# Will this change to a Trainium2 kernel pass its check?

The kernel runs 3 model parts in a row (w2v, aftf, olmo1) on the 8 cores of one Trainium2 chip. It is written with Tile and Bass and kept as a source tree under src/, which a build step joins into one file. The check builds it, runs it in the instruction-level simulator with the race detector on, and compares the outputs with a reference. The source before the change passes.

## The change

~~~diff
--- a/src/aftf/mix.py
+++ b/src/aftf/mix.py
@@ -24,12 +24,13 @@
     for r in range(4):
         step = nc.tensor.matmul(K.A.bank(bank)[:, 128 * r : 512], lhsT=src[:, r, :], rhs=K.A["nearT"][:, columns(r)], start=r == 0, stop=r == 3, skip_group_check=True)
     return s.pe.tick(step)
-def run(K):
+def run(K, loads=()):
     nc, a = K.nc, K.A
     vec, m = a["vec2"], a["negmax"]
     heT, hvT, sig, heN, hvN, rden = (a[n] for n in ("heT", "hvT", "sig", "heN", "hvN", "rden"))
     with section(K, "mix") as s:
         k, full = project(K, s, 0, "wk2", a["bkrow"][:, :])
+        K.stream.put(K, s, loads, full)
         s.dve.wait(full)
         top = s.dve.tick(nc.vector.tensor_reduce(out=m[:, 4:5], in_=k, axis=AX.X, op=ALU.max, negate=True))
         s.act.wait(top)
@@ -43,14 +44,13 @@
         gate = s.act.tick(nc.scalar.activation(out=sig[:, :], in_=q, func=ACTF.Sigmoid, bias=vec[:, BQ : BQ + 1], scale=1.0))
         hv = flip(K, s, a.half(0)[:, 0:512], hvT, hvN, both)
         s.dve.wait(weigh(K, s, 4, heN, he))
-        part = s.dve.tick(nc.vector.reciprocal(rden[:, :], a.bank(4)))
+        s.dve.wait(s.dve.tick(nc.vector.reciprocal(rden[:, :], a.bank(4))), gate)
+        part = s.dve.tick(nc.vector.tensor_tensor(out=rden[:, :], in0=rden[:, :], in1=sig[:, :], op=ALU.mult))
         s.dve.wait(weigh(K, s, 5, hvN, hv), part)
-        part = s.dve.tick(nc.vector.tensor_tensor(out=rden[:, :], in0=rden[:, :], in1=a.bank(5), op=ALU.mult))
-        s.dve.wait(part, gate)
         dst = a["mix2_s"][:, :, :].rearrange("p s (h i) -> p h s i", h=2)
         for h in range(2):
             two = lambda t: t[:, 256 * h : 256 * h + 256].rearrange("p (s i) -> p s i", i=32)
-            step = nc.vector.tensor_tensor(out=dst[:, h], in0=two(rden), in1=two(sig), op=ALU.mult)
+            step = nc.vector.tensor_tensor(out=dst[:, h], in0=two(rden), in1=two(a.bank(5)), op=ALU.mult)
         s.dve.tick(step)
         s.last(s.pe, a["x1_d"], a["wk2"], a["wv2"], a["wq2"], a["bkrow"], a["ones"], a["ident"], a["nearT"])
         s.last(s.dve, heT, hvT, sig, heN, hvN, rden, a["mix2_s"], vec, m, *a.pair[0:3])
--- a/src/common/exchange.py
+++ b/src/common/exchange.py
@@ -10,16 +10,19 @@
         K.round = (cc, iter(cc.sems))
         yield
         assert next(K.round[1], None) is None, "the round has transfers left"
-def send(K, dst, src, **how):
+def send(K, dst, src, later, **how):
     cc, sems = K.round
     arrived = next(sems)
     with K.nc.named_scope("send_" + src.tensor.name):
         inc = cc.remote_dma_broadcast_einops(dst, src, remote_sem=arrived, **how)
+        if later:
+            return lambda: cc.wait_inc(arrived, inc, acquire=[dst], block_collective=True)
         cc.wait_inc(arrived, inc, acquire=[dst])
-def gather(K, dst, src):
-    send(K, dst, src, repeat="R p c -> S p R c")
-def scatter(K, dst, src):
-    send(K, dst, src, rearrange="R p S c -> S p R c")
+def gather(K, dst, src, later=False):
+    flat = src if len(src.shape) == 2 else src.rearrange("p k t -> p (k t)")
+    return send(K, dst, flat, later, repeat="R p c -> S p R c")
+def scatter(K, dst, src, later=False):
+    return send(K, dst, src, later, rearrange="R p S c -> S p R c")
 def to_root(K, dst, parts):
     cc, sems = K.round
     arrived = next(sems)
--- a/src/common/mlp.py
+++ b/src/common/mlp.py
@@ -49,7 +49,7 @@
     with section(K, f"mlp_{p.hid}_{len(ups)}{len(downs)}") as s:
         banks = Banks(K, s)
         if beside:
-            beside.into(s)
+            beside.into(s, (4,))
         for other, steps in ((None, up(K, s, p, banks, ups)), (beside, down(K, s, p, banks, downs))):
             for _ in steps:
                 if banks.i == 1:
--- a/src/common/project.py
+++ b/src/common/project.py
@@ -1,6 +1,6 @@
 from src.common import norms
 from src.common.section import section
-from src.common.types import ALU
+from src.common.types import ACTF, ALU
 def matmuls(K, p):
     nc, a, T = K.nc, K.A, p.T
     mix, w = a[p.mix], a[p.w]
@@ -28,16 +28,23 @@
         s.last(s.pool, x, a[p.scratch], a["power"], a[p.after])
 def columns(K, p):
     nc, a, T = K.nc, K.A, p.T
-    z, h, vec, ps = a[p.z], a[p.h], a[p.vec], a.half(p.bank + 2)
+    z, h, vec = a[p.z], a[p.h], a[p.vec]
     with section(K, "columns_" + p.h) as s:
-        for k in range(8):
-            x = z[p.at : p.at + T, :].rearrange("p (f k) -> p f k", k=8)[:, :, k]
-            step = nc.tensor.transpose(ps[:, T * k : T * k + T], x, a["ident"][p.at : p.at + T, p.at : p.at + T])
-        s.dve.wait(s.pe.tick(step))
-        for k in range(8):
-            s1, s2 = vec[:, p.gain + k : p.gain + k + 1], vec[:, p.bias + k : p.bias + k + 1]
-            step = nc.vector.tensor_scalar(out=h[:, k, :], in0=ps[:, T * k : T * k + T], scalar1=s1, scalar2=s2, op0=ALU.mult, op1=ALU.add)
-        s.dve.tick(step)
+        for half, clock in enumerate((s.dve, s.act)):
+            ps = a.half(p.bank + 2 + half)
+            for k in range(4):
+                x = z[p.at : p.at + T, :].rearrange("p (f k) -> p f k", k=8)[:, :, 4 * half + k]
+                step = nc.tensor.transpose(ps[:, T * k : T * k + T], x, a["ident"][p.at : p.at + T, p.at : p.at + T])
+            clock.wait(s.pe.tick(step))
+            for k in range(4):
+                c = 4 * half + k
+                g, b = vec[:, p.gain + c : p.gain + c + 1], vec[:, p.bias + c : p.bias + c + 1]
+                out, in_ = h[:, c, :], ps[:, T * k : T * k + T]
+                if half:
+                    step = nc.scalar.activation(out=out, in_=in_, func=ACTF.Identity, bias=b, scale=g)
+                else:
+                    step = nc.vector.tensor_scalar(out=out, in0=in_, scalar1=g, scalar2=b, op0=ALU.mult, op1=ALU.add)
+            clock.tick(step)
+            s.last(clock, h, vec, a.pair[p.bank // 2 + 1])
         s.last(s.pe, z, a["ident"])
-        s.last(s.dve, h, vec, a.pair[p.bank // 2 + 1])
 
--- a/src/common/stream.py
+++ b/src/common/stream.py
@@ -1,5 +1,5 @@
 from src.common.section import section, whole
-RING = 4
+RING = 8
 class Stream:
     def __init__(self, tc):
         self.ring = [tc.alloc_semaphore(f"load{i}") for i in range(RING)]
--- a/src/olmo1/gateup.py
+++ b/src/olmo1/gateup.py
@@ -1,6 +1,6 @@
 from src.common.section import section
 from src.common.types import ACTF, ALU
-def quarter(K, q):
+def quarter(K, q, loads=()):
     nc, a = K.nc, K.A
     z, hid = a["z3_d"], a[f"hid3_s{q}"]
     names = (f"gate{q}", f"upw{q}")
@@ -12,6 +12,8 @@
                     lhsT = a[w][:, c // 8, c % 8, 128 * j : 128 * j + 128]
                     step = nc.tensor.matmul(ps[:, i, 0:256], lhsT=lhsT, rhs=z[:, :, 32 * c : 32 * c + 32], start=c == 0, stop=c == 15)
                 full = s.pe.tick(step)
+                if s.pe.n == 1:
+                    K.stream.put(K, s, loads, full)
                 if i == 0:
                     s.act.wait(full)
                     ready = s.act.tick(nc.scalar.activation(out=sg[:, :], in_=ps[:, 0, 0:256], func=ACTF.Silu))
--- a/src/olmo1/plan.py
+++ b/src/olmo1/plan.py
@@ -1,11 +1,11 @@
 from src.common.types import BF16, F32
 KB = 1024
-GATE_AT = (0, 46, 86, 70)
-DOWN_AT = (26, 34, 181, 143)
+GATE_AT = (0, 46, 86, 26)
+DOWN_AT = (70, 78, 181, 143)
 PLAN = {
-    **{f"gate{i}": (GATE_AT[i] * KB, (128, 2, 8, 256), BF16, (2, 2, 12, 13)[i], 16) for i in range(4)},
-    **{f"upw{i}": (GATE_AT[i] * KB + 8 * KB, (128, 2, 8, 256), BF16, (2, 2, 12, 13)[i], 16) for i in range(4)},
-    **{f"dn{i}": (DOWN_AT[i] * KB, (128, 8, 2, 256), BF16, (15, 15, 14, 14)[i], 17) for i in range(4)},
+    **{f"gate{i}": (GATE_AT[i] * KB, (128, 2, 8, 256), BF16, (2, 2, 12, 15)[i], 16) for i in range(4)},
+    **{f"upw{i}": (GATE_AT[i] * KB + 8 * KB, (128, 2, 8, 256), BF16, (2, 2, 12, 15)[i], 16) for i in range(4)},
+    **{f"dn{i}": (DOWN_AT[i] * KB, (128, 8, 2, 256), BF16, (13, 13, 14, 14)[i], 17) for i in range(4)},
     "z3_s": (67 * KB, (128, 16, 32), BF16, 15, 16),
     "z3_d": (135 * KB, (128, 8, 512), BF16, 11, 16),
     "sel": (44 * KB, (32, 224), BF16, 14, 17),
--- a/src/schedule.py
+++ b/src/schedule.py
@@ -25,21 +25,17 @@
     A, B, (C, D), P = GROUP["A"], GROUP["B"], aftf_groups.STRIPES, aftf_groups.PROJECT
     load_(K, "first", load.first(K))
     load.vectors(K)
-    load.biases(K)
-    load_(K, "heads", aftf_load.positions(K) + load.heads(K))
+    load_(K, "heads", load.heads(K) + aftf_load.positions(K) + load.kept(K))
     consts.make(K)
-    with exchange.round_of(K, 7, "h0_d0", "h0_d1", "mixA_d", "mixB_d", "hA_d", "pA_d0", "pA_d1"):
-        w2v_enter.run(K, 0)
+    with exchange.round_of(K, 6, "h0_1", "mixA_d", "mixB_d", "hA_d", "pA_d0", "pA_d1"):
         load.cast(K, 0, 16)
-        for b in range(2):
-            project.columns(K, w2v_enter.COLUMNS[b])
-            gather_rows(K, f"h0_d{b}", f"h0_s{b}")
-            if b == 0:
-                w2v_enter.run(K, 1)
+        w2v_enter.run(K)
+        gather(K, "h0_1", "h0_s")
+        load.biases(K)
         load.cast(K, 16, 39)
+        qkv.run(K, 0)
+        near.run(K)
         load.residual(K)
-        near.run(K)
-        qkv.run(K, 0)
         qkv.run(K, 1, load.second(K) + aftf_load.early(K))
         aftf_load.vectors(K)
         olmo1_load.vectors(K)
@@ -51,14 +47,14 @@
         project.matmuls(K, A)
         project.norm(K, A)
         project.columns(K, A)
-        gather_rows(K, "hA_d", "hA_s")
-        attend.steps(K, both, 5)
+        gather(K, "hA_d", "hA_s")
+        attend.steps(K, both, 6)
         mlp.run(K, A, range(4), loads=olmo1_load.gate_up(K, 0) + olmo1_load.gate_up(K, 1))
         mlp.run(K, A, downs=range(4), beside=both)
+        scatter(K, "mixB_d", "mixB_s")
         scatter(K, "pA_d0", "pA_s0")
         mlp.run(K, A, downs=range(4, 8))
         scatter(K, "pA_d1", "pA_s1")
-        scatter(K, "mixB_d", "mixB_s")
         aftf_load.cast(K)
         olmo1_load.cast(K)
     with exchange.round_of(K, 5, "x1_d", "hB_d", "mix2_d", "h2_d0", "h2_d1"):
@@ -66,12 +62,12 @@
         enter.run(K, a["yA"])
         project.matmuls(K, B)
         project.columns(K, aftf_groups.ENTER)
-        gather_rows(K, "x1_d", "x1_s")
+        x1 = gather(K, "x1_d", "x1_s", later=True)
         project.norm(K, B)
         project.columns(K, B)
-        gather_rows(K, "hB_d", "hB_s")
-        load_(K, "aftf_late", aftf_load.late(K))
-        mix.run(K)
+        x1()
+        gather(K, "hB_d", "hB_s")
+        mix.run(K, aftf_load.late(K))
         scatter(K, "mix2_d", "mix2_s")
         mlp.run(K, B, range(3))
         project.matmuls(K, P)
@@ -79,10 +75,10 @@
         mlp.run(K, B, (3,))
         for p in (C, D):
             project.columns(K, p)
-            gather_rows(K, p.hd, p.h)
+            gather(K, p.hd, p.h)
         mlp.run(K, B, downs=(0, 1, 2, 3))
     with exchange.round_of(K, 8, "y0_root", "p2_0_d0", "p2_0_d1", "p2_1_d0", "p2_1_d1", "pB_d0", "pB_d1", "z3_d"):
-        mlp.run(K, C, range(4), range(4), loads=olmo1_load.gate_up(K, 3))
+        mlp.run(K, C, range(4), range(4), loads=olmo1_load.down(K, 0) + olmo1_load.down(K, 1))
         scatter(K, "p2_0_d0", "p2_0_s0")
         mlp.run(K, C, downs=range(4, 8))
         scatter(K, "p2_0_d1", "p2_0_s1")
@@ -91,25 +87,24 @@
         olmo1_enter.run(K, a["y2"])
         mlp.run(K, B, downs=(4, 5))
         olmo1_enter.columns(K)
-        exchange.gather(K, a["z3_d"][:, :, :], a["z3_s"][:, :, :].rearrange("p c t -> p (c t)"))
+        z3 = gather(K, "z3_d", "z3_s", later=True)
         mlp.run(K, B, downs=(6, 7))
-        scatter(K, "pB_d0", "pB_s0")
-        scatter(K, "pB_d1", "pB_s1")
-        mlp.run(K, D, downs=range(8), loads=olmo1_load.gate_up(K, 2))
-        scatter(K, "p2_1_d0", "p2_1_s0")
-        scatter(K, "p2_1_d1", "p2_1_s1")
+        mlp.run(K, D, downs=range(8))
+        z3()
+        for name in ("pB_{}0", "pB_{}1", "p2_1_{}0", "p2_1_{}1"):
+            scatter(K, name.format("d"), name.format("s"))
+        gateup.quarter(K, 0, olmo1_load.gate_up(K, 2) + olmo1_load.gate_up(K, 3))
         stores.send_stripes(K, a["y0_root"], w2v.A.stripes, a["yA"])
-        gateup.quarter(K, 0)
         finish.run(K, B)
         finish.run(K, D)
     with exchange.round_of(K, 9, "y0_root", "y1_root", "res3", "hid3_d0", "hid3_d1", "hid3_d2", "hid3_d3", "y2_root0", "y2_root1"):
         scatter(K, "res3", "y2c")
         down.selector(K)
-        load_(K, "olmo1_4", olmo1_load.down(K, 0) + olmo1_load.down(K, 1) + olmo1_load.down(K, 2) + olmo1_load.down(K, 3))
+        load_(K, "olmo1_4", olmo1_load.down(K, 2) + olmo1_load.down(K, 3))
         for q in range(4):
             if q:
                 gateup.quarter(K, q)
-            exchange.gather(K, a[f"hid3_d{q}"][:, :, :], a[f"hid3_s{q}"][:, :, :].rearrange("p j t -> p (j t)"))
+            gather(K, f"hid3_d{q}", f"hid3_s{q}")
             if q == 1:
                 stores.send_stripes(K, a["y0_root"], w2v.B.stripes, a["yB"])
                 stores.send_stripes(K, a["y1_root"], ((0, 1), (256, 1)), a["y2"])
@@ -120,8 +115,8 @@
             stores.send_columns(K, a[f"y2_root{i}"], a[f"y3_{i}"])
     for i in range(2):
         stores.store(K, 2, a[f"y2_root{i}"], 128 * i)
-def gather_rows(K, dst, src):
-    exchange.gather(K, K.A[dst][:, :, :], K.A[src][:, :, :].rearrange("p k t -> p (k t)"))
+def gather(K, dst, src, later=False):
+    return exchange.gather(K, K.A[dst][:, :, :], K.A[src][:, :, :], later)
 def scatter(K, dst, src):
     exchange.scatter(K, K.A[dst][:, :, :], K.A[src][:, :, :])
 
--- a/src/w2v/attend.py
+++ b/src/w2v/attend.py
@@ -15,19 +15,21 @@
         self.K, self.s, self.i = K, None, 0
         self.todo = [u for g in groups for b in range(2) for u in units(g, b)]
         self.exps, self.scaled, self.flipped, self.copied, self.mixed = [], [], [], [], []
-    def into(self, s):
-        self.s = s
-        return self
+    def into(self, s, flips):
+        assert len(self.flipped) == len(self.copied) or self.flipped[-1][1] in flips, "transposes wait in a bank that is given up"
+        self.s, self.flips = s, flips
     def ends(self, i):
         return 0 <= i < len(self.todo) and (i + 1 == len(self.todo) or self.todo[i + 1][:2] != self.todo[i][:2])
     def step(self):
         K, s, i, n = self.K, self.s, self.i, len(self.todo)
         if 0 <= i - 4 < n:
-            self.copied.append(copy(K, s, self.todo[i - 4], i - 4, self.flipped[i - 4]))
+            self.copied.append(copy(K, s, self.todo[i - 4], i - 4, *self.flipped[i - 4]))
         if i < n:
-            self.exps.append(weigh(K, s, self.todo[i], i, self.exps[-2:-1], self.flipped[i - 4 : i - 3]))
+            self.exps.append(weigh(K, s, self.todo[i], i, self.exps[-2:-1], [m for m, _ in self.flipped[i - 4 : i - 3]]))
         if 0 <= i - 3 < n:
-            self.flipped.append(flip(K, s, i - 3, self.scaled[i - 3], self.copied[-1:]))
+            n_free = len(self.flips) - 1
+            bank = self.flips[(i - 3) % len(self.flips)]
+            self.flipped.append(flip(K, s, i - 3, bank, self.scaled[i - 3], self.copied[-1 - n_free : -n_free or None]))
         if 0 <= i - 1 < n:
             self.scaled.append(scale(K, s, i - 1, self.exps[i - 1]))
         if self.ends(i - 4):
@@ -59,23 +61,23 @@
     s.dve.wait(s.dve.tick(nc.vector.reciprocal(st[:, 2:3], st[:, 1:2])))
     s.last(s.dve, p, att)
     return s.dve.tick(nc.vector.tensor_scalar(out=p[:, :], in0=p[:, :], scalar1=st[:, 2:3], scalar2=None, op0=ALU.mult))
-def flip(K, s, i, ready, bank_free):
-    nc, p, ps = K.nc, K.A[f"p{i % 4}"], K.A.half(4)
+def flip(K, s, i, bank, ready, bank_free):
+    nc, p, ps = K.nc, K.A[f"p{i % 4}"], K.A.half(bank)
     s.pe.wait(ready, *bank_free)
     for r in range(5):
         step = nc.tensor.transpose(ps[:, 128 * r : 128 * r + 128], p[:, 128 * r : 128 * r + 128], K.A["ident"][:, :])
-    s.last(s.pe, p, K.A["ident"], K.A.pair[2])
-    return s.pe.tick(step)
-def copy(K, s, unit, i, ready):
+    s.last(s.pe, p, K.A["ident"], K.A.pair[bank // 2])
+    return s.pe.tick(step), bank
+def copy(K, s, unit, i, ready, bank):
     nc, a = K.nc, K.A
     _, b, e, _, c = unit
-    cols = a.half(4)[:, 0:640].rearrange("p (r t) -> p r t", r=5)
+    cols = a.half(bank)[:, 0:640].rearrange("p (r t) -> p r t", r=5)
     clock, put = (s.dve, nc.vector.tensor_copy) if i % 4 == 3 else (s.act, nc.scalar.copy)
     clock.wait(ready)
     for e1 in (0, 1) if e is None else (e,):
         pT, n = a[f"pT{2 * b + e1}"], 64 if e is None else 128
         step = put(pT[:, :, c : c + n], cols[:, :, 64 * e1 : 64 * e1 + 64] if e is None else cols)
-        s.last(clock, pT, a.pair[2])
+        s.last(clock, pT, a.pair[bank // 2])
     return clock.tick(step)
 def mix(K, s, g, b, ready, bank_free):
     nc, a, n = K.nc, K.A, g.spans[b][1]
@@ -93,7 +95,7 @@
     return s.dve.tick(step)
 def steps(K, attend, n):
     with section(K, f"attend{attend.i}") as s:
-        attend.into(s)
+        attend.into(s, (4, 6))
         for _ in range(n):
             attend.step()
 
--- a/src/w2v/enter.py
+++ b/src/w2v/enter.py
@@ -1,16 +1,61 @@
-from types import SimpleNamespace
 from src.common import norms
 from src.common.section import section
-from src.w2v.config import EPS
+from src.common.types import ACTF, ALU
+from src.w2v.config import BLOCK, EPS
 from src.w2v.load import BA, GA
-COLUMNS = [SimpleNamespace(T=80, at=0, z=f"xe{b}", h=f"h0_s{b}", vec="vec1", gain=GA, bias=BA, bank=2 * b) for b in range(2)]
-def run(K, b):
+TILES, ROWS = 5, 80
+def run(K):
     nc, a = K.nc, K.A
-    x, sc = a[f"xe{b}"], a["st1"][0:80, b, :]
-    with section(K, f"enter_w2v{b}") as s:
-        ready = norms.mean_var(s, nc, sc, norms.stats(s, nc, x, sc))
-        s.dve.wait(norms.rstd(s, nc, sc, EPS, a["power"][0:80, 0:1], ready))
-        s.dve.tick(norms.normalize(nc, x[:, :], x[:, :], sc))
-        s.last(s.dve, x, a["st1"])
-        s.last(s.pool, a["power"])
+    with section(K, "enter_w2v") as s:
+        seen = [stats(K, s, t) for t in range(2)]
+        rows = norms.stats(s, nc, a["xe1"], a["st1"][0:ROWS, TILES, :])
+        z = [normalize(K, s, t, seen[t]) for t in range(2)]
+        seen.append(stats(K, s, 2))
+        row_columns(K, s, rows, lambda: seen.append(stats(K, s, 3)))
+        seen.append(stats(K, s, 4))
+        z += [normalize(K, s, t, seen[t]) for t in range(2, TILES)]
+        flip(K, s, z)
+        s.last(s.pe, a["ident"], a["xe1"], *(a[f"xt{t}"] for t in range(TILES)))
+        s.last(s.pool, a["st1"], a["power"])
+        for e in (s.act, s.dve):
+            s.last(e, a["h0_0"], a["h0_s"], a["vec1"], a["st1"], a.pair[0], a.pair[1])
+def stats(K, s, t):
+    return norms.stats(s, K.nc, K.A[f"xt{t}"], K.A["st1"][:, t, :])
+def normalize(K, s, t, ready):
+    nc, x, sc = K.nc, K.A[f"xt{t}"][:, :], K.A["st1"][:, t, :]
+    ready = norms.rstd(s, nc, sc, EPS, K.A["power"][:, 0:1], norms.mean_var(s, nc, sc, ready))
+    s.act.wait(norms.shift(s, nc, sc, ready))
+    return s.act.tick(nc.scalar.activation(out=x, in_=x, func=ACTF.Identity, bias=sc[:, 14:15], scale=sc[:, 1:2]))
+def empty(K, s, clock, out, in_, k, full):
+    nc, vec = K.nc, K.A["vec1"]
+    g, b = vec[:, GA + k : GA + k + 1], vec[:, BA + k : BA + k + 1]
+    clock.wait(full)
+    if clock is s.act:
+        return s.act.tick(nc.scalar.activation(out=out, in_=in_, func=ACTF.Identity, bias=b, scale=g))
+    return s.dve.tick(nc.vector.tensor_scalar(out=out, in0=in_, scalar1=g, scalar2=b, op0=ALU.mult, op1=ALU.add))
+def row_columns(K, s, ready, between):
+    nc, a, sc = K.nc, K.A, K.A["st1"][0:ROWS, TILES, :]
+    x = a["xe1"]
+    ready = norms.rstd(s, nc, sc, EPS, a["power"][0:ROWS, 0:1], norms.mean_var(s, nc, sc, ready))
+    s.dve.wait(ready)
+    s.pe.wait(s.dve.tick(norms.normalize(nc, x[:, :], x[:, :], sc)))
+    between()
+    for half, clock in enumerate((s.act, s.dve)):
+        ps = a.half(2 + half)
+        for k in range(4):
+            c = x[:, :].rearrange("p (f k) -> p f k", k=8)[:, :, 4 * half + k]
+            step = nc.tensor.transpose(ps[:, ROWS * k : ROWS * k + ROWS], c, a["ident"][0:ROWS, 0:ROWS])
+        full = s.pe.tick(step)
+        for k in range(4):
+            empty(K, s, clock, a["h0_s"][:, 4 * half + k, :], ps[:, ROWS * k : ROWS * k + ROWS], 4 * half + k, full)
+def flip(K, s, z):
+    nc, a, emptied = K.nc, K.A, []
+    s.pe.wait(*z)
+    for k in range(8):
+        ps = a.half(k % 2)[:, 0:BLOCK]
+        s.pe.wait(*emptied[k - 2 : k - 1])
+        for t in range(TILES):
+            x = a[f"xt{t}"][:, :].rearrange("p (f k) -> p f k", k=8)[:, :, k]
+            step = nc.tensor.transpose(ps[:, 128 * t : 128 * t + 128], x, a["ident"][:, :])
+        emptied.append(empty(K, s, (s.act, s.dve)[k % 2], a["h0_0"][:, k, :], ps, k, s.pe.tick(step)))
 
--- a/src/w2v/load.py
+++ b/src/w2v/load.py
@@ -4,15 +4,16 @@
 from src.w2v.config import A, B, rows
 GA, BA, BQ, BK, BV, GM, BM, BUP = 0, 8, 16, 17, 18, 19, 27, 35
 def first(K):
-    x, out = K.ins["w2v_x"], []
-    for b in range(2):
-        t = K.A[f"xe{b}"]
-        out.append((t, t[0:64, :], x[bass.ds(K.rank * 64 + 640 * b, 64), :]))
-        out.append((t, t[64:80, :], x[bass.ds(K.rank * 16 + 640 * b + 512, 16), :]))
+    x, xe, xt = K.ins["w2v_x"], K.A["xe1"], [K.A[f"xt{t}"] for t in range(5)]
+    tiles = [(xt[t], xt[t][:, :], x[128 * t : 128 * t + 128, :]) for t in range(5)]
+    rest = [(xe, xe[0:64, :], x[bass.ds(K.rank * 64 + 640, 64), :]), (xe, xe[64:80, :], x[bass.ds(K.rank * 16 + 1152, 16), :])]
+    return tiles[:2] + rest + tiles[2:]
+def kept(K):
+    out = []
     for g in (A, B):
         t = K.A[f"x{g.name}b"]
         for h, (start, step) in enumerate(g.stripes):
-            out.append((t, t[32 * h : 32 * h + 32, :], rows(x, start, step, K.rank * 32, 32)))
+            out.append((t, t[32 * h : 32 * h + 32, :], rows(K.ins["w2v_x"], start, step, K.rank * 32, 32)))
     return out
 def heads(K):
     return [folded(K, f"w{n}1", "w2v_w_" + n) for n in "vkq"]
--- a/src/w2v/plan.py
+++ b/src/w2v/plan.py
@@ -1,9 +1,11 @@
 from src.common.types import BF16, F32
 KB = 1024
 PLAN = {
-    **{f"xe{b}": ((46 + 2 * b) * KB, (80, 1024), BF16, 0, 0) for b in range(2)},
-    **{f"h0_s{b}": (50 * KB + 1280 * b, (128, 8, 80), BF16, 0, 1) for b in range(2)},
-    **{f"h0_d{b}": (10 * KB * b, (128, 8, 640), BF16, 0, 1) for b in range(2)},
+    **{f"xt{t}": ((46 + 2 * t) * KB, (128, 1024), BF16, 0, 0) for t in range(5)},
+    "xe1": (56 * KB, (80, 1024), BF16, 0, 0),
+    "h0_s": (58 * KB, (128, 8, 80), BF16, 0, 1),
+    "h0_0": (0, (128, 8, 640), BF16, 0, 1),
+    "h0_1": (10 * KB, (128, 8, 640), BF16, 0, 1),
     "wq1": (121 * KB, (128, 8, 128), BF16, 0, 1),
     "wk1": (123 * KB, (128, 8, 128), BF16, 0, 1),
     "wv1": (125 * KB, (128, 8, 128), BF16, 0, 1),
@@ -44,7 +46,7 @@
     "vec1": (197 * KB, (128, 40), F32, 0, 13),
     "bo1": (66 * KB, (96, 1024), BF16, 0, 1),
     "bd1": (68 * KB, (96, 1024), BF16, 0, 13),
-    "st1": (62 * KB + 512, (128, 2, 16), F32, 0, 1),
+    "st1": (62 * KB + 512, (128, 6, 16), F32, 0, 1),
     "stg1": (197 * KB + 768, (128, 2, 16), F32, 4, 13),
     "att1": (63 * KB, (128, 20, 4), F32, 2, 6),
     "zg": (64 * KB, (96, 1024), BF16, 4, 7),
--- a/src/w2v/qkv.py
+++ b/src/w2v/qkv.py
@@ -2,30 +2,33 @@
 from src.common.types import ACTF, ALU
 from src.w2v.config import BLOCK
 from src.w2v.load import BK, BQ, BV
-def parts(h, k):
+def parts(K, b, k):
+    h = K.A[f"h0_{b}"]
+    if b == 0:
+        return h[:, k, 0:512], h[:, k, 512:640]
     return h[:, :, 80 * k : 80 * k + 64], h[:, :, 80 * k + 64 : 80 * k + 80]
 def run(K, b, loads=()):
     nc, a = K.nc, K.A
-    h, vec, kT, v = a[f"h0_d{b}"], a["vec1"], a["kT"], a["v"]
+    vec, kT, v = a["vec1"], a["kT"], a["v"]
     with section(K, f"qkv{b}") as s:
-        vT = biased(K, s, a["vT"], 0, a.pair[0], BV, s.pe.tick(columns(K, a.pair[0], "wv1", h)))
+        vT = biased(K, s, a["vT"], 0, a.pair[0], BV, s.pe.tick(columns(K, a.pair[0], "wv1", b)))
         K.stream.put(K, s, loads, vT)
-        biased(K, s, kT, BLOCK * b, a.pair[1], BK, s.pe.tick(columns(K, a.pair[1], "wk1", h)))
-        queries(K, s, b, s.pe.tick(columns(K, a.pair[2], "wq1", h)))
+        biased(K, s, kT, BLOCK * b, a.pair[1], BK, s.pe.tick(columns(K, a.pair[1], "wk1", b)))
+        queries(K, s, b, s.pe.tick(columns(K, a.pair[2], "wq1", b)))
         s.pe.wait(vT)
         ps = a.half(6)[:, 0:640]
         for t in range(5):
             step = nc.tensor.transpose(ps[:, 128 * t : 128 * t + 128], a["vT"][:, 128 * t : 128 * t + 128], a["ident"][:, :])
         s.act.wait(s.pe.tick(step))
         s.act.tick(nc.scalar.copy(v[:, 5 * b : 5 * b + 5, :], ps.rearrange("p (t f) -> p t f", t=5)))
-        s.last(s.pe, h, a["wk1"], a["wq1"], a["wv1"], a["vT"], a["ident"])
+        s.last(s.pe, a[f"h0_{b}"], a["wk1"], a["wq1"], a["wv1"], a["vT"], a["ident"])
         s.last(s.act, kT, v, vec, a.pair[0], a.pair[1], a.pair[3])
         s.last(s.dve, a["qA"], a["qB"], vec, a.pair[2])
-def columns(K, ps, w, h):
+def columns(K, ps, w, b):
     nc, a = K.nc, K.A
     for half, n in ((0, 512), (1, 128)):
         for k in range(8):
-            step = nc.tensor.matmul(ps[:, half, 0:n], lhsT=a[w][:, k, :], rhs=parts(h, k)[half], start=k == 0, stop=k == 7)
+            step = nc.tensor.matmul(ps[:, half, 0:n], lhsT=a[w][:, k, :], rhs=parts(K, b, k)[half], start=k == 0, stop=k == 7)
     return step
 def biased(K, s, out, c0, ps, bias, full):
     s.act.wait(full)
~~~

## Review

The diff raises RING in src/common/stream.py from 4 to 8 and adds K.stream.put calls inside gateup.quarter and mix.run. This look asks how put orders a load against earlier users of its bytes, how the ring semaphores are counted, and what the done wait is.

~~~text
$ cat -n src/common/stream.py | sed -n '1,60p'
1	from src.common.section import section, whole
2	RING = 4
3	class Stream:
4	    def __init__(self, tc):
5	        self.ring = [tc.alloc_semaphore(f"load{i}") for i in range(RING)]
6	        self.turn = 0
7	    def put(self, K, s, loads, *marks):
8	        s.sp.wait(*marks)
9	        for tensor, dst, src in loads:
10	            sem = self.ring[self.turn % RING]
11	            n = s.loads.get(sem.num, 0)
12	            if self.turn >= RING:
13	                K.nc.sync.wait_ge(sem, n)
14	            s.loads[sem.num] = n + 16
15	            K.nc.sync.dma_start(out=dst, in_=src).then_inc(sem, 16)
16	            s.done.setdefault((sem, n + 16), []).append(whole(tensor))
17	            self.turn += 1
18	    def issue(self, K, name, loads):
19	        with section(K, "load_" + name) as s:
20	            self.put(K, s, loads)
21	def folded(K, name, src, k=8):
22	    t = K.A[name]
23	    return t, whole(t), K.ins[src][:, :].rearrange("(p k) n -> p k n", k=k)
24	def blocked(K, name, src):
25	    t = K.A[name]
26	    return t, whole(t), K.ins[src][:, :].rearrange("(k p) n -> p k n", p=128)
~~~

The lines show that put makes the SP clock wait on its marks, waits for the earlier count of the ring semaphore only from turn RING on, takes that count from s.loads, and files each target under s.done. They leave open what s.loads starts from. This look, from the import on line 1, asks how section sets loads, done, last and the tile releases.

~~~text
$ cat -n src/common/section.py | sed -n '1,80p'
1	from contextlib import contextmanager
2	ENGINES = ("tensor", "scalar", "vector", "gpsimd")
3	def whole(t):
4	    return t[tuple(slice(None) for _ in t.shape)]
5	class Clock:
6	    def __init__(self, section, engine, sem):
7	        self.section, self.engine, self.sem, self.n, self.seen = section, engine, sem, 0, {}
8	    def tick(self, step):
9	        step.then_inc(self.sem, 1)
10	        self.n += 1
11	        return self, self.n
12	    def wait(self, *marks):
13	        for clock, n in marks:
14	            if clock.section is self.section and self.seen.get(clock, 0) < n:
15	                self.seen[clock] = n
16	                self.engine.wait_ge(clock.sem, n)
17	class Section:
18	    def __init__(self, nc, sems, done):
19	        self.done, self.at_end, self.loads = done, {}, {}
20	        self.sp = Clock(self, nc.sync, None)
21	        self.clocks = [Clock(self, getattr(nc, e), sem) for e, sem in zip(ENGINES, sems)]
22	        self.pe, self.act, self.dve, self.pool = self.clocks
23	    def free(self, mark, *tensors):
24	        self.done.setdefault((mark[0].sem, mark[1]), []).extend(map(whole, tensors))
25	    def last(self, clock, *tensors):
26	        for t in tensors:
27	            self.at_end[clock, t.name] = t
28	    def close(self):
29	        for (clock, _), t in self.at_end.items():
30	            self.free((clock, clock.n), t)
31	        for c in self.clocks:
32	            if c.n:
33	                self.done.setdefault((c.sem, c.n), [])
34	@contextmanager
35	def section(K, name):
36	    done = {}
37	    with K.nc.named_scope(name), K.tc.tile_critical(name=name, done=done):
38	        s = Section(K.nc, K.sems, done)
39	        yield s
40	        s.close()
~~~

The lines show that s.loads begins empty in each section, that Clock.wait drops marks of another section, and that at_end frees a tile at the clock's final count. From the hunks on src/w2v/plan.py, this look asks which tiles share the bytes of xt0 to xt4, xe1, h0_s and the larger st1 during stages 0 and 1.

~~~text
$ cat -n src/w2v/plan.py | sed -n '1,75p'
1	from src.common.types import BF16, F32
2	KB = 1024
3	PLAN = {
4	    **{f"xe{b}": ((46 + 2 * b) * KB, (80, 1024), BF16, 0, 0) for b in range(2)},
5	    **{f"h0_s{b}": (50 * KB + 1280 * b, (128, 8, 80), BF16, 0, 1) for b in range(2)},
6	    **{f"h0_d{b}": (10 * KB * b, (128, 8, 640), BF16, 0, 1) for b in range(2)},
7	    "wq1": (121 * KB, (128, 8, 128), BF16, 0, 1),
8	    "wk1": (123 * KB, (128, 8, 128), BF16, 0, 1),
9	    "wv1": (125 * KB, (128, 8, 128), BF16, 0, 1),
10	    "vT": (190 * KB, (128, 640), BF16, 1, 1),
11	    "qA": (135 * KB, (128, 512), BF16, 1, 6),
12	    "qB": (136 * KB, (128, 768), BF16, 1, 6),
13	    "kT": (137 * KB + 512, (128, 1280), BF16, 1, 6),
14	    "v": (140 * KB, (128, 10, 128), BF16, 1, 6),
15	    "p0": (142 * KB + 512, (128, 640), BF16, 2, 6),
16	    "p1": (142 * KB + 1792, (128, 640), BF16, 2, 6),
17	    "p2": (142 * KB + 3072, (128, 640), BF16, 2, 6),
18	    "p3": (142 * KB + 4352, (128, 640), BF16, 2, 6),
19	    **{f"pT{i}": ((181 * KB, 147 * KB + 512)[i // 2] + 4480 * (i % 2), (128, 5, 448), BF16, 2, 6) for i in range(4)},
20	    "wo1": (70 * KB, (128, 8, 1024), BF16, 0, 7),
21	    "wup1": (86 * KB, (128, 8, 512), BF16, 0, 9),
22	    "wdn1": (94 * KB, (128, 4, 1024), BF16, 0, 11),
23	    "xA": (102 * KB, (64, 1024), F32, 0, 8),
24	    "xB": (106 * KB, (96, 1024), F32, 0, 13),
25	    "xAb": (110 * KB, (64, 1024), BF16, 0, 1),
26	    "xBb": (112 * KB, (96, 1024), BF16, 0, 1),
27	    "mixA_s": (114 * KB, (128, 8, 64), BF16, 2, 4),
28	    "mixA_d": (115 * KB, (128, 8, 64), BF16, 0, 4),
29	    "mixB_s": (116 * KB, (128, 8, 96), BF16, 3, 7),
30	    "mixB_d": (117 * KB + 512, (128, 8, 96), BF16, 0, 7),
31	    "hA_s": (121 * KB, (128, 8, 64), BF16, 4, 6),
32	    "hB_s": (122 * KB, (128, 8, 96), BF16, 7, 9),
33	    "hA_d": (127 * KB, (128, 8, 512), BF16, 0, 6),
34	    "hB_d": (143 * KB, (128, 8, 768), BF16, 7, 9),
35	    "hidA": (159 * KB, (128, 4, 512), BF16, 6, 6),
36	    "hidB": (159 * KB, (128, 4, 768), BF16, 9, 11),
37	    **{f"pA_s{h}": (165 * KB + 4096 * h, (128, 8, 256), BF16, 6, 8) for h in range(2)},
38	    **{f"pA_d{h}": (173 * KB + 4096 * h, (128, 8, 256), BF16, 0, 8) for h in range(2)},
39	    **{f"pB_s{h}": (181 * KB + 6144 * h, (128, 8, 384), BF16, 11, 13) for h in range(2)},
40	    **{f"pB_d{h}": (143 * KB + 6144 * h, (128, 8, 384), BF16, 11, 13) for h in range(2)},
41	    "yA": (193 * KB, (64, 1024), BF16, 8, 10),
42	    "yB": (195 * KB, (96, 1024), BF16, 13, 14),
43	    "vec1_b": (199 * KB, (128, 40), BF16, 0, 1),
44	    "vec1": (197 * KB, (128, 40), F32, 0, 13),
45	    "bo1": (66 * KB, (96, 1024), BF16, 0, 1),
46	    "bd1": (68 * KB, (96, 1024), BF16, 0, 13),
47	    "st1": (62 * KB + 512, (128, 2, 16), F32, 0, 1),
48	    "stg1": (197 * KB + 768, (128, 2, 16), F32, 4, 13),
49	    "att1": (63 * KB, (128, 20, 4), F32, 2, 6),
50	    "zg": (64 * KB, (96, 1024), BF16, 4, 7),
51	}
~~~

The lines leave 46 to 62 KB free of other w2v tiles in stage 0, and st1 at six rows ends at 62 KB plus 896, below att1 at 63 KB. The other plans may still use those bytes. From the KB entries, this look asks which tiles outside src/w2v/plan.py lie there or at 26 to 42 KB or 70 to 86 KB, where the diff swaps gate3 with dn0 and dn1.

~~~text
$ grep -rnE 'KB.*(BF16|F32)' src/aftf
src/aftf/plan.py:4:    "pos": (42 * KB, (128, 4, 512), BF16, 0, 9),
src/aftf/plan.py:5:    "nearT": (156 * KB + 256, (128, 1280), BF16, 0, 10),
src/aftf/plan.py:6:    "wq2": (22 * KB, (128, 8, 128), BF16, 0, 10),
src/aftf/plan.py:7:    "wk2": (24 * KB, (128, 8, 128), BF16, 0, 10),
src/aftf/plan.py:8:    "wv2": (20 * KB, (128, 8, 128), BF16, 0, 10),
src/aftf/plan.py:9:    "wup2": (26 * KB, (128, 8, 512), BF16, 0, 14),
src/aftf/plan.py:10:    "wdn2": (34 * KB, (128, 4, 1024), BF16, 0, 14),
src/aftf/plan.py:11:    "wo2": (70 * KB, (128, 8, 1024), BF16, 8, 12),
src/aftf/plan.py:12:    "x1_s": (123 * KB + 512, (128, 8, 64), BF16, 8, 10),
src/aftf/plan.py:13:    "x1_d": (135 * KB, (128, 8, 512), BF16, 7, 10),
src/aftf/plan.py:14:    "heT": (62 * KB, (128, 512), BF16, 10, 10),
src/aftf/plan.py:15:    "hvT": (63 * KB, (128, 512), BF16, 10, 10),
src/aftf/plan.py:16:    "sig": (64 * KB, (128, 512), BF16, 10, 10),
src/aftf/plan.py:17:    "heN": (65 * KB, (128, 4, 128), BF16, 10, 10),
src/aftf/plan.py:18:    "hvN": (66 * KB, (128, 4, 128), BF16, 10, 10),
src/aftf/plan.py:19:    "rden": (114 * KB, (128, 512), F32, 10, 10),
src/aftf/plan.py:20:    "mix2_s": (119 * KB, (128, 8, 64), BF16, 10, 12),
src/aftf/plan.py:21:    "mix2_d": (120 * KB, (128, 8, 64), BF16, 10, 12),
src/aftf/plan.py:22:    "xC": (110 * KB, (64, 1024), F32, 8, 15),
src/aftf/plan.py:23:    "zg2": (205 * KB, (64, 1024), BF16, 8, 15),
src/aftf/plan.py:24:    **{f"h2_s{h}": (124 * KB + 512 + 512 * h, (128, 8, 32), BF16, 12, 14) for h in range(2)},
src/aftf/plan.py:25:    **{f"h2_d{h}": ((127 + 4 * h) * KB, (128, 8, 256), BF16, 10, 14) for h in range(2)},
src/aftf/plan.py:26:    **{f"hid2_{h}": ((155 + 2 * h) * KB, (128, 4, 256), BF16, 14, 14) for h in range(2)},
src/aftf/plan.py:27:    **{f"p2_{h}_s{j}": ((165 + 4 * h + 2 * j) * KB, (128, 8, 128), BF16, 14, 15) for h in range(2) for j in range(2)},
src/aftf/plan.py:28:    **{f"p2_{h}_d{j}": ((173 + 4 * h + 2 * j) * KB, (128, 8, 128), BF16, 10, 15) for h in range(2) for j in range(2)},
src/aftf/plan.py:29:    "y2": (42 * KB, (64, 1024), BF16, 15, 17),
src/aftf/plan.py:30:    "bo2": (199 * KB, (64, 1024), BF16, 5, 8),
src/aftf/plan.py:31:    "bd2": (201 * KB, (64, 1024), BF16, 5, 15),
src/aftf/plan.py:32:    "vec2": (197 * KB + 160, (128, 40), F32, 0, 15),
src/aftf/plan.py:33:    "vec2_b": (198 * KB, (128, 40), BF16, 0, 7),
src/aftf/plan.py:34:    "stg2": (197 * KB + 512, (128, 3, 16), F32, 4, 15),
src/aftf/plan.py:35:    "negmax": (198 * KB + 512, (128, 8), F32, 0, 10),
src/aftf/plan.py:36:    "bkrow": (198 * KB + 128, (1, 128), BF16, 0, 10),
~~~

The lines put wup2 and wdn2 at 26 to 42 KB until stage 14 and wo2 at 70 to 86 KB until stage 12; the swap starts gate3 at 15 and dn0, dn1 at 13. They show no tile at 46 to 62 KB. The hunk on src/olmo1/plan.py leads here: which olmo1 tiles share bytes with those and with yA at 193 KB, which schedule now sends after quarter 0?

~~~text
$ cat -n src/olmo1/plan.py | sed -n '1,50p'
1	from src.common.types import BF16, F32
2	KB = 1024
3	GATE_AT = (0, 46, 86, 70)
4	DOWN_AT = (26, 34, 181, 143)
5	PLAN = {
6	    **{f"gate{i}": (GATE_AT[i] * KB, (128, 2, 8, 256), BF16, (2, 2, 12, 13)[i], 16) for i in range(4)},
7	    **{f"upw{i}": (GATE_AT[i] * KB + 8 * KB, (128, 2, 8, 256), BF16, (2, 2, 12, 13)[i], 16) for i in range(4)},
8	    **{f"dn{i}": (DOWN_AT[i] * KB, (128, 8, 2, 256), BF16, (15, 15, 14, 14)[i], 17) for i in range(4)},
9	    "z3_s": (67 * KB, (128, 16, 32), BF16, 15, 16),
10	    "z3_d": (135 * KB, (128, 8, 512), BF16, 11, 16),
11	    "sel": (44 * KB, (32, 224), BF16, 14, 17),
12	    "sel_f": (45 * KB, (32, 224), F32, 14, 14),
13	    "res3": (20 * KB, (32, 8, 256), BF16, 16, 17),
14	    **{f"hid3_s{q}": ((62 + q) * KB, (128, 2, 256), BF16, 16, 17) for q in range(4)},
15	    **{f"hid3_d{q}": ((102 + 8 * q) * KB, (128, 8, 512), BF16, 16, 17) for q in range(4)},
16	    "sg0": (193 * KB, (128, 256), F32, 16, 16),
17	    "sg1": (194 * KB, (128, 256), F32, 16, 16),
18	    **{f"y3_{i}": (66 * KB + 512 * i, (128, 256), BF16, 17, 17) for i in range(2)},
19	    "y2c": (16 * KB, (32, 8, 256), BF16, 15, 17),
20	    "vec3": (197 * KB + 320, (128, 16), F32, 0, 15),
21	    "vec3_b": (197 * KB + 384, (128, 16), BF16, 0, 5),
22	}
~~~

The lines put sg0 and sg1 at 193 and 194 KB, 1 KB each, stage 16, on the 2 KB of yA at 193 KB listed to stage 10. What releases yA is still open. From K.A in the hunks, this look asks where the plan entries become tiles, where the stage numbers turn into releases and what serves bank, half and pair.

~~~text
$ grep -rnE 'PLAN|def (half|bank|__getitem__|stage|free|release|send_stripes|send_columns|store|selector|late|early|positions|down|gate_up)\b|tile_critical|alloc|sg\[|"sg|yA"' src
src/olmo1/down.py:3:def selector(K):
src/olmo1/gateup.py:9:            ps, sg = a.pair[(2 * q + j) % 4], a[f"sg{j}"]
src/olmo1/gateup.py:17:                    ready = s.act.tick(nc.scalar.activation(out=sg[:, :], in_=ps[:, 0, 0:256], func=ACTF.Silu))
src/olmo1/gateup.py:19:            done = s.dve.tick(nc.vector.tensor_tensor(out=hid[:, j, :], in0=sg[:, :], in1=ps[:, 1, 0:256], op=ALU.mult))
src/olmo1/plan.py:5:PLAN = {
src/olmo1/plan.py:16:    "sg0": (193 * KB, (128, 256), F32, 16, 16),
src/olmo1/plan.py:17:    "sg1": (194 * KB, (128, 256), F32, 16, 16),
src/olmo1/load.py:6:def gate_up(K, q):
src/olmo1/load.py:14:def down(K, q):
src/schedule.py:16:PLAN = {**consts.PLAN, **w2v_plan.PLAN, **aftf_plan.PLAN, **olmo1_plan.PLAN}
src/schedule.py:20:        K = Kernel(tc, ins, outs, arena.Arena(nc, slab, PLAN))
src/schedule.py:66:        enter.run(K, a["yA"])
src/schedule.py:101:        stores.send_stripes(K, a["y0_root"], w2v.A.stripes, a["yA"])
src/common/section.py:23:    def free(self, mark, *tensors):
src/common/section.py:37:    with K.nc.named_scope(name), K.tc.tile_critical(name=name, done=done):
src/common/arena.py:19:        self.t = {n: nc.alloc_sbuf_tensor_at(n, list(s), t, offset=base + o) for n, (o, s, t, _, _) in plan.items()}
src/common/arena.py:22:        self.pair = [nc.alloc_psum_tensor(f"pair{i}", [128, 2, 512], F32) for i in range(PAIRS)]
src/common/arena.py:23:    def __getitem__(self, name):
src/common/arena.py:25:    def bank(self, i):
src/common/arena.py:27:    def half(self, i):
src/common/stream.py:5:        self.ring = [tc.alloc_semaphore(f"load{i}") for i in range(RING)]
src/common/mlp.py:31:def down(K, s, p, banks, tiles):
src/common/consts.py:3:PLAN = {
src/common/context.py:18:        self.sems = [self.tc.alloc_semaphore("steps_" + e) for e in ENGINES]
src/common/stores.py:3:def send_stripes(K, dst, stripes, src):
src/common/stores.py:7:def send_columns(K, dst, src):
src/common/stores.py:9:def store(K, out, src, row=0):
src/aftf/plan.py:3:PLAN = {
src/aftf/load.py:15:def positions(K):
src/aftf/load.py:17:def early(K):
src/aftf/load.py:23:def late(K):
src/w2v/plan.py:3:PLAN = {
src/w2v/plan.py:41:    "yA": (193 * KB, (64, 1024), BF16, 8, 10),
~~~

The lines show tensors placed by alloc_sbuf_tensor_at in src/common/arena.py line 19 at fixed offsets, with the stage numbers unused on that line, and yA read on lines 66 and 101 of the old schedule. How overlaps are policed is not shown. This look asks what src/common/arena.py does with the stage numbers and what bank and half return.

~~~text
$ cat -n src/common/arena.py | sed -n '1,40p'
1	from src.common.types import BF16, F32
2	SIZE = 207 * 1024
3	PAIRS = 4
4	def width(shape, dtype):
5	    n = 4 if dtype == F32 else 2
6	    for d in shape[1:]:
7	        n *= d
8	    return n
9	def check(plan):
10	    rows = [(o, o + width(s, t), a, b, n) for n, (o, s, t, a, b) in plan.items()]
11	    for i, (lo, hi, a, b, n) in enumerate(rows):
12	        assert hi <= SIZE and lo % 32 == 0, f"{n} ends at {hi}"
13	        for lo2, hi2, a2, b2, n2 in rows[:i]:
14	            assert hi <= lo2 or hi2 <= lo or b < a2 or b2 < a, f"{n} and {n2} share bytes in stages {max(a, a2)}..{min(b, b2)}"
15	class Arena:
16	    def __init__(self, nc, slab, plan):
17	        check(plan)
18	        base = nc.lookup_mloc(slab).addr
19	        self.t = {n: nc.alloc_sbuf_tensor_at(n, list(s), t, offset=base + o) for n, (o, s, t, _, _) in plan.items()}
20	        for name, shape in (("y0_root", [1280, 1024]), ("y1_root", [512, 1024]), ("y2_root0", [128, 2048]), ("y2_root1", [128, 2048])):
21	            self.t[name] = nc.dram_tensor(name, shape, BF16)
22	        self.pair = [nc.alloc_psum_tensor(f"pair{i}", [128, 2, 512], F32) for i in range(PAIRS)]
23	    def __getitem__(self, name):
24	        return self.t[name]
25	    def bank(self, i):
26	        return self.pair[i // 2][:, i % 2, :]
27	    def half(self, i):
28	        return self.pair[i // 2][:, i % 2, :].bitcast(BF16)
~~~

The lines show that stage numbers feed one overlap assertion on line 14, so yA, listed to 10, and sg0, sg1, listed at 16, pass it wherever the send stands; the real order decides. From alloc_sbuf_tensor_at on line 19 and block_collective in the diff, this look asks how the libraries treat a read of bytes that another tensor wrote and whether wait_inc takes that argument.

~~~text
$ grep -rnE 'def alloc_sbuf_tensor_at|block_collective|another tensor|other tensor|different tensor|stale|clobber|overwritten by|uninitiali[sz]ed|not written|unwritten' lib/concourse
(library or docs, not printed)
~~~

The list is capped; it names uninitialised-read checks and no owner check in what it shows. In lib/concourse/open_sends.py, line 656 points to block_collective as something a waiter passes. The diff's later=True leaves sends open across other sections. This look asks what that file demands of a send whose wait comes later.

~~~text
$ cat -n lib/concourse/open_sends.py | sed -n '600,670p'
(library or docs, not printed)
~~~

Those lines concern resets of descriptor rings under open sends; whether the delayed waits meet a reset is not shown. From the grep of send_stripes and the moved call in schedule, this look asks whether src/common/stores.py reads its source tile at the call, or through an earlier copy that would spare yA from quarter 0.

~~~text
$ cat -n src/common/stores.py | sed -n '1,30p'
1	from src.common import exchange
2	from src.w2v.config import rows
3	def send_stripes(K, dst, stripes, src):
4	    def parts(rank):
5	        return [(rows(dst, first, step, 32 * rank, 32), src[32 * h : 32 * h + 32, :]) for h, (first, step) in enumerate(stripes)]
6	    exchange.to_root(K, dst, parts)
7	def send_columns(K, dst, src):
8	    exchange.to_root(K, dst, lambda rank: [(dst[:, 256 * rank : 256 * rank + 256], src[:, :])])
9	def store(K, out, src, row=0):
10	    with K.tc.If(K.rank == 0):
11	        K.nc.sync.dma_start(out=K.outs[out][row : row + src.shape[0], :], in_=src[:, :])
~~~

The diff moves quarter 0 ahead of the yA send, and the grep printed lines 9, 17 and 19 of src/olmo1/gateup.py as users of sg. This look asks whether both sg tiles are written for quarter 0, over all partitions, and which engine marks release them and guard the new loads.

~~~text
$ cat -n src/olmo1/gateup.py | sed -n '1,30p'
1	from src.common.section import section
2	from src.common.types import ACTF, ALU
3	def quarter(K, q):
4	    nc, a = K.nc, K.A
5	    z, hid = a["z3_d"], a[f"hid3_s{q}"]
6	    names = (f"gate{q}", f"upw{q}")
7	    with section(K, f"gateup{q}") as s:
8	        for j in range(2):
9	            ps, sg = a.pair[(2 * q + j) % 4], a[f"sg{j}"]
10	            for i, w in enumerate(names):
11	                for c in range(16):
12	                    lhsT = a[w][:, c // 8, c % 8, 128 * j : 128 * j + 128]
13	                    step = nc.tensor.matmul(ps[:, i, 0:256], lhsT=lhsT, rhs=z[:, :, 32 * c : 32 * c + 32], start=c == 0, stop=c == 15)
14	                full = s.pe.tick(step)
15	                if i == 0:
16	                    s.act.wait(full)
17	                    ready = s.act.tick(nc.scalar.activation(out=sg[:, :], in_=ps[:, 0, 0:256], func=ACTF.Silu))
18	            s.dve.wait(full, ready)
19	            done = s.dve.tick(nc.vector.tensor_tensor(out=hid[:, j, :], in0=sg[:, :], in1=ps[:, 1, 0:256], op=ALU.mult))
20	            s.free(done, a.pair[(2 * q + j) % 4], sg)
21	        s.last(s.pe, z, *(a[w] for w in names))
22	        s.last(s.dve, hid)
~~~

The lines show that send_stripes slices its source directly, and quarter 0 has ACT write sg0 and sg1 whole, freeing each at a DVE tick. The open point is how the check names a read of yA after that. From the capped library list, this look asks for a rule on overlapping tensors or on bytes last written through another tensor.

~~~text
$ grep -rnE '(another|other|different|newer|new) (tensor|tile|owner|allocation)('"'"'s)?\b.*(read|wrote|written|overlap|bytes|alias)|(read|reads|overlap|overlaps|alias|aliases|bytes).*(another|other|newer) (tensor|tile|owner|allocation)|def alloc_sbuf_tensor_at' lib/concourse
(library or docs, not printed)
~~~

The last result pointed to lib/concourse/bass_interp_rust.pyi, line 462: by default the simulator raises when a read meets unwritten bytes or bytes that another tensor was the last to write. The decisive hazard is yA at 193 KB. The delayed waits, the attend flips in banks 4 and 6, the norms helpers and the early load order stay open. Does the run stop at the yA send?

## Verdict

1. The change moves stores.send_stripes of yA behind gateup.quarter(K, 0); before, the send stood ahead of it.
2. src/w2v/plan.py line 41 puts yA at 193 KB, 1024 BF16 a row, so 193 to 195 KB. src/olmo1/plan.py lines 16-17 put sg0 at 193 KB and sg1 at 194 KB, 256 F32 each, 1 KB each: together they cover the bytes of yA.
3. src/common/arena.py line 14 compares listed stages (yA 8-10, sg 16) and cannot see the moved send; line 19 places tensors at fixed offsets.
4. src/olmo1/gateup.py lines 8-17 write sg0 and sg1 whole for j 0 and 1 in quarter 0. src/common/stores.py lines 3-6 slice yA directly, without a copy. Before, the send stood ahead of these writes; now it follows the overwrite.
5. lib/concourse/bass_interp_rust.pyi line 462 says that reading another tensor's bytes raises by default. Outcome: bad read.
6. Swapped gate3 and dn0/dn1: wup2, wdn2 end at stage 14 and wo2 at 12, ahead of 15 and 13 (plans). xt, xe1 and h0_s at 46-60 KB meet no other stage-0 tile in the three plans read; the consts plan was not read.
7. Open, weighed lower: the ring of 8 (s.loads starts empty in each section, section.py line 19; resets unread), delayed wait_inc and ring resets (open_sends.py lines 653-659), attend flips in bank 6, norms.shift, the earlier mixB scatter.

Forecast: bad read.

## The check

~~~text
tile_stack_w2v_aftf_olmo1.py: 35 modules, 1115 lines
E   concourse.bass_interp.WorkerFailure: Worker process crashed during simulation: 1 (exit code 1), 2 (exit code 1), 3 (exit code 1), 4 (exit code 1), 5 (exit code 1), 6 (exit code 1), 7 (exit code 1), 8 (exit code 1)
E   Worker 1 raised RuntimeError: Attempt to read data for sbuf tensor timed_kernel/yA_148 (id: 61) accessed memory that's potentially conflicting with
E     - timed_kernel/sg0_225 (debug: Some(OpDebugInfo(OpDebugInfoData { op_name: None, tensorizer_id: None, filename: Some("tile_stack_w2v_aftf_olmo1.py"), lineno: Some(385), bass_funcname: Some("common_arena__Arena.__init__"), kernel_name: Some("test_tile_stack_w2v_aftf_olmo1:timed_kernel"), 
E     - timed_kernel/sg1_226 (debug: Some(OpDebugInfo(OpDebugInfoData { op_name: None, tensorizer_id: None, filename: Some("tile_stack_w2v_aftf_olmo1.py"), lineno: Some(385), bass_funcname: Some("common_arena__Arena.__init__"), kernel_name: Some("test_tile_stack_w2v_aftf_olmo1:timed_kernel"), 
E    [len(self.mem_ids) = 144]
E   caused by RuntimeError: in instruction I-2458: OpDebugInfo(OpDebugInfoData { op_name: None, tensorizer_id: None, filename: Some("tile_stack_w2v_aftf_olmo1.py"), lineno: Some(441), bass_funcname: Some("common_exchange__to_root"), kernel_name: Some("test_tile_stack_w2v_aftf_olmo1:timed_kernel"), 
E   (The other workers' errors are in this exception's `raised`, and on stderr.)
1 failed
~~~

## Finding the cause

The output confirms a read of yA that meets sg0 and sg1, raised in to_root of the exchange. src/common/consts.py holds a PLAN that the second grep listed and no look has opened. This look asks which bytes it takes, so that a free place for sg0 and sg1 can be chosen against every plan.

~~~text
$ cat -n src/common/consts.py | sed -n '1,30p'
1	from src.common.types import ALU, BF16, F32
2	KB = 1024
3	PLAN = {
4	    "ident": (203 * KB, (128, 128), BF16, 0, 17),
5	    "power": (203 * KB + 256, (128, 8), F32, 0, 17),
6	    "ones": (204 * KB, (1, 512), BF16, 0, 17),
7	    "ident_f": (64 * KB + 512, (128, 128), F32, 0, 0),
8	}
9	def make(K):
10	    nc, f, b = K.nc, K.A["ident_f"], K.A["ident"]
11	    nc.gpsimd.memset(f[:, :], 0.0)
12	    nc.gpsimd.affine_select(out=f[:, :], in_=f[:, :], pattern=[[-1, 128]], compare_op=ALU.not_equal, fill=1.0, base=0, channel_multiplier=1)
13	    nc.gpsimd.tensor_copy(b[:, :], f[:, :])
14	    nc.gpsimd.memset(K.A["power"][:, :], -0.5)
15	    nc.gpsimd.memset(K.A["ones"][:, :], 1.0)
~~~

The lines show consts between 203 and 205 KB and from 64.5 KB on, so 159 to 161 KB holds hidA, hidB and no tile listed at stage 16. Whether hidB is truly finished before quarter 0 depends on the order of calls. This look asks what stands before and after quarter 0 in the changed schedule.

~~~text
$ cat -n src/schedule.py | sed -n '60,122p'
60	    with exchange.round_of(K, 5, "x1_d", "hB_d", "mix2_d", "h2_d0", "h2_d1"):
61	        finish.run(K, A)
62	        enter.run(K, a["yA"])
63	        project.matmuls(K, B)
64	        project.columns(K, aftf_groups.ENTER)
65	        x1 = gather(K, "x1_d", "x1_s", later=True)
66	        project.norm(K, B)
67	        project.columns(K, B)
68	        x1()
69	        gather(K, "hB_d", "hB_s")
70	        mix.run(K, aftf_load.late(K))
71	        scatter(K, "mix2_d", "mix2_s")
72	        mlp.run(K, B, range(3))
73	        project.matmuls(K, P)
74	        project.norm(K, P)
75	        mlp.run(K, B, (3,))
76	        for p in (C, D):
77	            project.columns(K, p)
78	            gather(K, p.hd, p.h)
79	        mlp.run(K, B, downs=(0, 1, 2, 3))
80	    with exchange.round_of(K, 8, "y0_root", "p2_0_d0", "p2_0_d1", "p2_1_d0", "p2_1_d1", "pB_d0", "pB_d1", "z3_d"):
81	        mlp.run(K, C, range(4), range(4), loads=olmo1_load.down(K, 0) + olmo1_load.down(K, 1))
82	        scatter(K, "p2_0_d0", "p2_0_s0")
83	        mlp.run(K, C, downs=range(4, 8))
84	        scatter(K, "p2_0_d1", "p2_0_s1")
85	        mlp.run(K, D, range(4))
86	        finish.run(K, C)
87	        olmo1_enter.run(K, a["y2"])
88	        mlp.run(K, B, downs=(4, 5))
89	        olmo1_enter.columns(K)
90	        z3 = gather(K, "z3_d", "z3_s", later=True)
91	        mlp.run(K, B, downs=(6, 7))
92	        mlp.run(K, D, downs=range(8))
93	        z3()
94	        for name in ("pB_{}0", "pB_{}1", "p2_1_{}0", "p2_1_{}1"):
95	            scatter(K, name.format("d"), name.format("s"))
96	        gateup.quarter(K, 0, olmo1_load.gate_up(K, 2) + olmo1_load.gate_up(K, 3))
97	        stores.send_stripes(K, a["y0_root"], w2v.A.stripes, a["yA"])
98	        finish.run(K, B)
99	        finish.run(K, D)
100	    with exchange.round_of(K, 9, "y0_root", "y1_root", "res3", "hid3_d0", "hid3_d1", "hid3_d2", "hid3_d3", "y2_root0", "y2_root1"):
101	        scatter(K, "res3", "y2c")
102	        down.selector(K)
103	        load_(K, "olmo1_4", olmo1_load.down(K, 2) + olmo1_load.down(K, 3))
104	        for q in range(4):
105	            if q:
106	                gateup.quarter(K, q)
107	            gather(K, f"hid3_d{q}", f"hid3_s{q}")
108	            if q == 1:
109	                stores.send_stripes(K, a["y0_root"], w2v.B.stripes, a["yB"])
110	                stores.send_stripes(K, a["y1_root"], ((0, 1), (256, 1)), a["y2"])
111	        stores.store(K, 0, a["y0_root"])
112	        stores.store(K, 1, a["y1_root"])
113	        for i in range(2):
114	            down.run(K, i)
115	            stores.send_columns(K, a[f"y2_root{i}"], a[f"y3_{i}"])
116	    for i in range(2):
117	        stores.store(K, 2, a[f"y2_root{i}"], 128 * i)
118	def gather(K, dst, src, later=False):
119	    return exchange.gather(K, K.A[dst][:, :, :], K.A[src][:, :, :], later)
120	def scatter(K, dst, src):
121	    exchange.scatter(K, K.A[dst][:, :, :], K.A[src][:, :, :])
~~~

The plans show hidA and hidB as the tiles whose bytes reach 159 to 161 KB, with listed stages that end at 6 and 11. The names may be formed from a group field. This look asks which lines of src name hid tiles, so that the last reader of hidB can be placed against quarter 0.

~~~text
$ grep -rnE 'hid[AB]|p\.hid|hid=|hid2_|hid3_' src
src/olmo1/down.py:15:            hid, dn, c = a[f"hid3_d{j // 2}"], a[f"dn{j // 2}"], 256 * (j % 2) + 128 * i
src/olmo1/gateup.py:5:    z, hid = a["z3_d"], a[f"hid3_s{q}"]
src/olmo1/plan.py:14:    **{f"hid3_s{q}": ((62 + q) * KB, (128, 2, 256), BF16, 16, 17) for q in range(4)},
src/olmo1/plan.py:15:    **{f"hid3_d{q}": ((102 + 8 * q) * KB, (128, 8, 512), BF16, 16, 17) for q in range(4)},
src/schedule.py:100:    with exchange.round_of(K, 9, "y0_root", "y1_root", "res3", "hid3_d0", "hid3_d1", "hid3_d2", "hid3_d3", "y2_root0", "y2_root1"):
src/schedule.py:107:            gather(K, f"hid3_d{q}", f"hid3_s{q}")
src/common/mlp.py:18:    h, w, hid = a[p.hd], a[p.wup], a[p.hid]
src/common/mlp.py:33:    w, hid = a[p.wdn], a[p.hid]
src/common/mlp.py:49:    with section(K, f"mlp_{p.hid}_{len(ups)}{len(downs)}") as s:
src/aftf/groups.py:7:        T=32, at=32 * h, z="zg2", h=f"h2_s{h}", vec="vec2", gain=GM, bias=BM, bank=2 * h, hd=f"h2_d{h}", wup="wup2", hid=f"hid2_{h}", bup=BUP,
src/aftf/plan.py:26:    **{f"hid2_{h}": ((155 + 2 * h) * KB, (128, 4, 256), BF16, 14, 14) for h in range(2)},
src/w2v/groups.py:8:        after="bd1", bank=bank, hd=f"h{n}_d", wup="wup1", hid="hid" + n, bup=BUP, wdn="wdn1", ps=f"p{n}_s", pd=f"p{n}_d", y="y" + n, at=0,
src/w2v/plan.py:37:    "hidA": (159 * KB, (128, 4, 512), BF16, 6, 6),
src/w2v/plan.py:38:    "hidB": (159 * KB, (128, 4, 768), BF16, 9, 11),
~~~

The results answer both questions: mlp reads hid through p.hid, src/w2v/groups.py line 8 builds hidB, and the last mlp on B stands on line 91 of src/schedule.py, ahead of quarter 0 on line 96. Bytes 159 to 161 KB hold no other tile listed at stage 16. Does placing sg0 and sg1 there let the later yA send read its own bytes?

The message names a read of yA in to_root, called by send_stripes, that meets bytes written through sg0 and sg1. yA lies at 193 to 195 KB (src/w2v/plan.py line 41); sg0 and sg1 lie at 193 and 194 KB (src/olmo1/plan.py lines 16-17). In the changed src/schedule.py, quarter 0 on line 96 runs before the yA send on line 97; ACT writes both sg tiles in quarter 0 (src/olmo1/gateup.py line 17), then the send reads yA. Before the change the send stood first. The move of quarter 0 ahead of the send set the failure off. The assertion in src/common/arena.py line 14 saw yA end at stage 10 and sg begin at 16, so it did not object.

~~~diff
--- a/src/olmo1/plan.py
+++ b/src/olmo1/plan.py
@@ -13,8 +13,8 @@
     "res3": (20 * KB, (32, 8, 256), BF16, 16, 17),
     **{f"hid3_s{q}": ((62 + q) * KB, (128, 2, 256), BF16, 16, 17) for q in range(4)},
     **{f"hid3_d{q}": ((102 + 8 * q) * KB, (128, 8, 512), BF16, 16, 17) for q in range(4)},
-    "sg0": (193 * KB, (128, 256), F32, 16, 16),
-    "sg1": (194 * KB, (128, 256), F32, 16, 16),
+    "sg0": (159 * KB, (128, 256), F32, 16, 16),
+    "sg1": (160 * KB, (128, 256), F32, 16, 16),
     **{f"y3_{i}": (66 * KB + 512 * i, (128, 256), BF16, 17, 17) for i in range(2)},
     "y2c": (16 * KB, (32, 8, 256), BF16, 15, 17),
     "vec3": (197 * KB + 320, (128, 16), F32, 0, 15),
~~~

The yA send should now read bytes last written through yA, because sg0 and sg1 move to the bytes of hidB, whose last mlp precedes quarter 0. The check likely passes; the delayed waits and the attend flips remain unread and could still raise another failure.

~~~text
tile_stack_w2v_aftf_olmo1.py: 35 modules, 1115 lines
Relative error of output 0 in the simulator: 3.564e-03
Relative error of output 1 in the simulator: 4.761e-03
Relative error of output 2 in the simulator: 5.763e-03
1 passed
~~~

## Why

In src/schedule.py the change moved the send of yA behind gateup.quarter(K, 0). It left yA at 193 to 195 KB (src/w2v/plan.py), with sg0 and sg1 at 193 and 194 KB (src/olmo1/plan.py lines 16-17). Quarter 0 writes both sg tiles, so the send found their bytes; the run stopped in to_root, naming yA, sg0 and sg1. The assertion in src/common/arena.py found no clash, because the listed stages, 8 to 10 for yA and 16 for sg0 and sg1, do not meet. Moving sg0 and sg1 to 159 and 160 KB was the sole edit, and the next run passed with the send still behind quarter 0. In these runs, sending yA after quarter 0 failed while sg0 and sg1 shared its bytes, whereas sending it first, or giving them other bytes, held.

Read before the verdict: src/common/stream.py:1-60, src/common/section.py:1-80, src/w2v/plan.py:1-75, src/olmo1/plan.py:1-50, src/common/arena.py:1-40, lib/concourse/open_sends.py:600-670, src/common/stores.py:1-30, src/olmo1/gateup.py:1-30.
